# Will this change to a Trainium2 kernel pass its check?

The kernel runs 3 model parts in a row (gemma270, modernb, openelm) on the 8 cores of one Trainium2 chip. It is written with Tile and Bass and kept as a source tree under src/, which a build step joins into one file. The check builds it, runs it in the instruction-level simulator with the race detector on, and compares the outputs with a reference. The source before the change passes.

## The change

~~~diff
--- a/src/schedule.py
+++ b/src/schedule.py
@@ -131,7 +131,9 @@
     score, soft, mix = ({i: partial(f, k, l, of[i], i) for i in of} for f in (attn.score, attn.soft, attn.mix))
     scale, turn = ({i: partial(f, k, l, i) for i in of} for f in (attn.scale, attn.turn))
     score[0](), score[1](), soft[0](), soft[1]()
-    scale[0](), turn[0](), score[2](), soft[2]()
+    scale[0](), turn[0]()
+    beat(k, 4, 20)
+    score[2](), soft[2]()
     scale[1](), score[3](), turn[1](), mix[0](), soft[3]()
     scale[2](), score[4](), turn[2](), mix[1](), soft[4]()
     scale[3](), mix[2](), turn[3](), scale[4](), mix[3](), turn[4]()
@@ -152,15 +154,16 @@
         rows.turn(k, tokens, bank)
         k.x.gather("y0" + tokens.g.name, (k.g.y0[:, tokens.g.first : tokens.g.first + tokens.n, :], tokens.rows[:], "R p f -> S R p f", {}))
     constants(k)
-    beat(k, 3, 26)
+    beat(k, 3, 30)
     k.stream.send(behind=[k.m.own, k.m.halo])
     m_attn.clear(k)
     for n in (HALO, OWN):
         m_norm.stats(k, n)
     m_norm.center(k, HALO)
-    beat(k, 3, 10)
+    beat(k, 3, 14)
     m_norm.center(k, OWN)
     m_norm.residual(k)
+    beat(k, 3, 8)
     m_qkv.keys(k, w)
     m_qkv.queries(k, w)
     m_qkv.values(k, w, 0)
~~~

## Review

The diff adds or enlarges calls of beat in src/schedule.py, with k, a second argument 3 or 4 and a count. Where is beat defined, and which other lines in src/ call it or name the pulse it may use?

~~~text
$ grep -rnE 'beat|pulse|Pulse' src
src/schedule.py:3:from src.common.pulse import beat
src/schedule.py:60:    beat(k, 3, 10)
src/schedule.py:155:    beat(k, 3, 26)
src/schedule.py:161:    beat(k, 3, 10)
src/schedule.py:173:    beat(k, 0, 16)
src/common/pulse.py:3:def beat(k, bank, count):
src/common/pulse.py:5:    with Section(k, "pulse") as s:
~~~

The grep showed beat defined at src/common/pulse.py:3, opening a Section named pulse, with four calls in src/schedule.py before the change, on banks 3 and 0. What does beat write, in which bank, on which engine, and does anything depend on count?

~~~text
$ cat -n src/common/pulse.py | sed -n '1,12p'
1	from src.common.arena import wide
2	from src.common.order import Section
3	def beat(k, bank, count):
4	    nc, c, bank = k.nc, k.c, k.arena.bank[bank]
5	    with Section(k, "pulse") as s:
6	        out = wide(bank, [128])
7	        for _ in range(count):
8	            mm = nc.tensor.matmul(out, c.ident(), c.ones[:], start=True, stop=True)
9	        s.pe(mm)
10	        s.ends(pe=[c.eye, c.ones, bank])
~~~

The pulse file showed that beat issues count tensor matmuls into the view wide(bank, [128]), reads c.ident() and c.ones, and ends with c.eye, c.ones and the bank as pe. Which tiles of src/schedule.py surround the changed calls, and what order do the score, scale, turn and mix steps have?

~~~text
$ cat -n src/schedule.py | sed -n '110,185p'
110	        norm.gained(k, "g1", a, pl.norm[1])
111	    proj.down(k, l, b, w, range(2, 5))
112	    k.stream.free(w.down)
113	    if l == 0:
114	        norm.pre(k, "g1", a, DOWN[A][2])
115	    norm.post(k, f"g{l}_down", b, DOWN[B], pl.norm[6 + l])
116	    if l == 0:
117	        send_kv(k, 1, a, k.gw[1])
118	        norm.gained(k, "g1", b, pl.norm[1])
119	        norm.pre(k, "g1", b, DOWN[B][2])
120	        query.project(k, 1, a, k.gw[1])
121	def send_kv(k, l, t, w):
122	    pl = k.g
123	    kv.project(k, l, t, w)
124	    k.x.gather(
125	        f"g{l}{t.g.name}",
126	        (pl.keys[l][t.g][:].rearrange("p r e n -> p r (e n)"), t.ks[:].rearrange("p e n -> p (e n)"), "R p f -> S p R f", {}),
127	        (pl.vals[l][t.g][:], t.vs[:], "R (c p) f -> S (R p) c f", {"p": 16}),
128	    )
129	def attend(k, l, a, b, w):
130	    pl, of = k.g, {i: t for t in (a, b) for i in t.g.tiles}
131	    score, soft, mix = ({i: partial(f, k, l, of[i], i) for i in of} for f in (attn.score, attn.soft, attn.mix))
132	    scale, turn = ({i: partial(f, k, l, i) for i in of} for f in (attn.scale, attn.turn))
133	    score[0](), score[1](), soft[0](), soft[1]()
134	    scale[0](), turn[0](), score[2](), soft[2]()
135	    scale[1](), score[3](), turn[1](), mix[0](), soft[3]()
136	    scale[2](), score[4](), turn[2](), mix[1](), soft[4]()
137	    scale[3](), mix[2](), turn[3](), scale[4](), mix[3](), turn[4]()
138	    proj.out(k, l, a, w)
139	    mix[4]()
140	    norm.post(k, f"g{l}_out", a, OUT[A], pl.norm[2 + l])
141	    norm.gained(k, f"g{l}_out", a, pl.norm[4 + l])
142	    proj.out(k, l, b, w)
143	    norm.pre(k, f"g{l}_out", a, OUT[A][2])
144	def modernb(k):
145	    nc, pl, w = k.nc, k.m, k.mw
146	    a, b = (k.g.tok[g] for g in GROUPS)
147	    enter.pick(k, a, 8, 32)
148	    enter.pick(k, b, 40, 32)
149	    enter.hand(k, 4)
150	    enter.receive(k)
151	    for tokens, bank in ((a, 5), (b, 6)):
152	        rows.turn(k, tokens, bank)
153	        k.x.gather("y0" + tokens.g.name, (k.g.y0[:, tokens.g.first : tokens.g.first + tokens.n, :], tokens.rows[:], "R p f -> S R p f", {}))
154	    constants(k)
155	    beat(k, 3, 26)
156	    k.stream.send(behind=[k.m.own, k.m.halo])
157	    m_attn.clear(k)
158	    for n in (HALO, OWN):
159	        m_norm.stats(k, n)
160	    m_norm.center(k, HALO)
161	    beat(k, 3, 10)
162	    m_norm.center(k, OWN)
163	    m_norm.residual(k)
164	    m_qkv.keys(k, w)
165	    m_qkv.queries(k, w)
166	    m_qkv.values(k, w, 0)
167	    m_attn.score(k)
168	    m_qkv.values(k, w, 1)
169	    k.stream.free(w.k, w.q, w.v)
170	    k.stream.send()
171	    for i in range(3):
172	        m_attn.soft(k, i)
173	    beat(k, 0, 16)
174	    for i in range(3):
175	        m_attn.turn(k, i)
176	    m_attn.mix(k)
177	    m_out.project(k, w)
178	    k.stream.free(w.o)
179	    k.stream.send()
180	    m_mlp.gate(k, w)
181	    k.stream.free(w.gate, w.up)
182	    k.stream.send(2)
183	    m_mlp.down(k, w)
184	    k.stream.free(w.down)
185	def store_y0(k, g):
~~~

The pulse file's first lines import wide from src/common/arena.py and Section from src/common/order.py. How does the arena place bank 3 and bank 4 in memory, how many bytes or tiles share a bank, and what does wide return?

~~~text
$ cat -n src/common/arena.py | sed -n '1,60p'
1	from concourse import mybir
2	F32, BF16 = mybir.dt.float32, mybir.dt.bfloat16
3	WIDTH = {F32: 4, BF16: 2}
4	P = 128
5	MAP = {
6	    "const": (0, 4 * 1024),
7	    "wire": (4 * 1024, 32 * 1024),
8	    "work": (36 * 1024, 44 * 1024),
9	    "side": (80 * 1024, 18 * 1024),
10	    "cache": (98 * 1024, 10 * 1024),
11	    "ring": (108 * 1024, 99 * 1024 + 512),
12	}
13	PSUM = (2, 2, 1, 1, 1, 1)
14	class Shelf:
15	    def __init__(self, arena, name):
16	        self.arena, self.name = arena, name
17	        first, size = MAP[name]
18	        self.first, self.at, self.end = arena.base + first, arena.base + first, arena.base + first + size
19	    def reopen(self):
20	        self.at = self.first
21	    def put(self, name, shape, dtype=BF16):
22	        size = WIDTH[dtype]
23	        for n in shape[1:]:
24	            size *= n
25	        here = self.at
26	        self.at = here + (size + 31) // 32 * 32
27	        assert self.at <= self.end, f"shelf {self.name} is full at {name}: {self.at - self.end} bytes over"
28	        return self.arena.at(name, shape, dtype, here)
29	class Arena:
30	    def __init__(self, nc):
31	        self.nc = nc
32	        total = max(first + size for first, size in MAP.values())
33	        self.base = (nc.sbuf_base + 63) // 64 * 64
34	        nc.alloc_sbuf_tensor("slab", [P, self.base - nc.sbuf_base + total], mybir.dt.uint8)
35	        self.shelf = {name: Shelf(self, name) for name in MAP}
36	        self.bank = []
37	        for size in PSUM:
38	            tensor = nc.alloc_psum_tensor(f"psum{len(self.bank)}", [P, 512 * size], F32)
39	            self.bank += [Bank(tensor, i) for i in range(size)]
40	    def at(self, name, shape, dtype, offset):
41	        return self.nc.alloc_sbuf_tensor_at(name, list(shape), dtype, offset=offset)
42	class Bank:
43	    def __init__(self, psum, i):
44	        self.psum, self.first = psum, 512 * i
45	    def __getitem__(self, _):
46	        return self.psum[:]
47	def wide(bank, dims, at=0):
48	    return cut(bank.psum[:, bank.first + at :], dims)
49	def half(bank, dims):
50	    return cut(bank.psum[:, bank.first : bank.first + 512].bitcast(BF16), dims)
51	def cut(ap, dims):
52	    size = 1
53	    for n in dims:
54	        size *= n
55	    ap = ap[:, :size]
56	    if len(dims) == 1:
57	        return ap
58	    names = "abcde"[: len(dims)]
59	    return ap.rearrange(f"p ({' '.join(names)}) -> p {' '.join(names)}", **dict(zip(names, dims)))
~~~

The pulse file's lines 5, 9 and 10 use Section, s.pe and s.ends from src/common/order.py. What do those calls make the scheduler order, and are the matmuls of a beat before the last one covered by any dependency?

~~~text
$ cat -n src/common/order.py | sed -n '1,60p'
1	LANES = ("pe", "act", "dve", "pool", "load")
2	SETS = 2
3	class Lanes:
4	    def __init__(self, tc):
5	        self.sets = [{lane: tc.alloc_semaphore(f"s{i}_{lane}") for lane in LANES} for i in range(SETS)]
6	        self.turn = 0
7	    def next(self):
8	        self.turn += 1
9	        return self.sets[self.turn % SETS]
10	class Section:
11	    def __init__(self, k, name):
12	        self.k, self.name = k, name
13	        self.count, self.seen, self.table = dict.fromkeys(LANES, 0), {}, {}
14	    def __enter__(self):
15	        self.sems = self.k.lanes.next()
16	        self.guard = self.k.tc.tile_critical(name=self.name, done=self.table)
17	        self.guard.__enter__()
18	        return self
19	    def __exit__(self, *error):
20	        return self.guard.__exit__(*error)
21	    def mark(self, lane, inst, by=1):
22	        inst.then_inc(self.sems[lane], by)
23	        self.count[lane] += by
24	        return lane, self.count[lane]
25	    def pe(self, inst):
26	        return self.mark("pe", inst)
27	    def act(self, inst):
28	        return self.mark("act", inst)
29	    def dve(self, inst):
30	        return self.mark("dve", inst)
31	    def pool(self, inst):
32	        return self.mark("pool", inst)
33	    def load(self, inst):
34	        return self.mark("load", inst, 16)
35	    def wait(self, engine, *points):
36	        for lane, n in points:
37	            if self.seen.get((id(engine), lane), 0) < n:
38	                self.seen[id(engine), lane] = n
39	                engine.wait_ge(self.sems[lane], n)
40	    def done(self, point, *tensors):
41	        lane, n = point
42	        listed = {t[:].tensor.name: t[:] for t in tensors}
43	        self.table.setdefault((self.sems[lane], n), []).extend(listed.values())
44	    def ends(self, **lanes):
45	        for lane in LANES:
46	            if self.count[lane]:
47	                self.done((lane, self.count[lane]), *lanes.pop(lane, ()))
48	        assert not lanes, f"{self.name}: no marks on {list(lanes)}"
~~~

Order lines 5 to 9 showed two semaphore sets taken alternately, and line 16 opens tile_critical with done=self.table; ordering of earlier matmuls in a beat was not shown there. Since each added beat shifts which set later Sections take, where does the library define tile_critical and its clearing or waiting?

~~~text
$ grep -rnE 'tile_critical|done_table|critical_done|\bdone\b.*(:|=)|sem_clear|clear_sem' lib/concourse
(library or docs, not printed)
~~~

The grep pointed to lib/concourse/tile_rust.pyi lines 849 to 854 for tile_critical with its done table. What does the signature's comment say of the order between sections, the clearing of reused semaphores, and memory missing from done?

~~~text
$ cat -n lib/concourse/tile_rust.pyi | sed -n '846,925p'
(library or docs, not printed)
~~~

The stub showed that tile_critical accepts done but no comment on order, clearing or memory missing from done. The docs may hold the rules: which lines of docs/ speak of done= and of a semaphore being reused by a later tile_critical section?

~~~text
$ grep -rnE 'done=|reus.*semaphore|semaphore.*reus|semaphore.*(later|next|another|other) (section|body|tile_critical)|critical.*clear|clear.*critical' docs
(library or docs, not printed)
~~~

The grep pointed to docs/trainium-docs/programming-models/02-tile.md lines 118 to 160, where values count from the section's entry and sections may share a semaphore. On what conditions may sections share one, and what must the kernel order itself when semaphore sets alternate?

~~~text
$ cat -n docs/trainium-docs/programming-models/02-tile.md | sed -n '116,166p'
(library or docs, not printed)
~~~

The Tile page, lines 145 to 162, showed for sections with done= that the values of a listed semaphore count from section entry, that this core's increments wait for the count of the previous section sharing the semaphore, and that later code which depends on what the body did with a tile in done= waits for the value given there; so parity is likely ordered. Open is live data: the diff's beats overwrite banks 4 and 3 between steps, with columns 0 to 127 written. Which lines of src/ take which bank?

~~~text
$ grep -rnE 'bank\[|bank\(|^[A-Z_, ]*(OUT|DOWN|SCORE|SOFT|TURN|MIX|BANK|SUM|QKV|PV)[A-Z_, ]* = ' src
src/modernb/norm.py:18:    x, stat, flat, h, bank = pl.raw[n], pl.stat[n], pl.flat[n], pl.h, k.arena.bank[NORM[n]]
src/modernb/norm.py:29:    nc, pl, bank = k.nc, k.m, k.arena.bank[RESIDUAL]
src/modernb/config.py:10:KEYS, TURNED = (0, 1, 2), (3, 4, 5)
src/modernb/config.py:13:SCORE, TURN = (2, 3, 6), (4, 5, 7)
src/modernb/config.py:14:MIX, OUT, MEAN, SUMS = 0, 5, 6, 4
src/modernb/config.py:16:DOWN, ROWS = 7, 5
src/modernb/mlp.py:9:    banks = [k.arena.bank[i] for i in GATE]
src/modernb/mlp.py:33:    by, br = (k.arena.bank[i] for i in (DOWN, ROWS))
src/modernb/attn.py:10:    banks = [k.arena.bank[i] for i in SCORE]
src/modernb/attn.py:20:    nc, pl, bank, p = k.nc, k.m, k.arena.bank[SCORE[i]], k.m.p[i]
src/modernb/attn.py:30:    nc, pl, c, bank, p, diag = k.nc, k.m, k.c, k.arena.bank[TURN[i]], k.m.p[i], k.m.diag[i]
src/modernb/attn.py:49:    nc, pl, bank = k.nc, k.m, k.arena.bank[MIX]
src/modernb/enter.py:33:    banks = [k.arena.bank[i] for i in banks]
src/modernb/enter.py:53:    nc, pl, bank = k.nc, k.m, k.arena.bank[bank]
src/modernb/qkv.py:9:    raw, rot = ([k.arena.bank[i] for i in banks] for banks in (KEYS, TURNED))
src/modernb/qkv.py:32:    raw, rot = (k.arena.bank[i] for i in QUERY)
src/modernb/qkv.py:52:    banks = [k.arena.bank[i] for i in VALS[tile]]
src/modernb/out.py:9:    by, bm, bs = (k.arena.bank[i] for i in (OUT, MEAN, SUMS))
src/schedule.py:55:    gains.turn(k, pl.norm, bank[2])
src/schedule.py:56:    gains.turn(k, pl.knorm, bank[2])
src/schedule.py:57:    gains.turn(k, pl.qnorm, bank[2])
src/schedule.py:69:        gains.turn(k, g, bank[(0, 2, 6)[i % 3]])
src/gemma/proj.py:13:    nc, n, bank = k.nc, t.n, k.arena.bank[banks[0][0]]
src/gemma/norm.py:16:    (by, _), (bs, at) = ((k.arena.bank[i], at) for i, at in banks[:2])
src/gemma/norm.py:28:    bank = k.arena.bank[i]
src/gemma/query.py:10:    banks = [k.arena.bank[i] for i in QUERY[t.g]]
src/gemma/query.py:36:    nc, c, n, bank = k.nc, k.c, t.n, k.arena.bank[ROWS[t.g]]
src/gemma/config.py:19:SCORE = ((2,), (0,), (2,), (0,), (2, 4))
src/gemma/config.py:20:TURN = (5, 6)
src/gemma/config.py:21:MIX = 7
src/gemma/config.py:22:OUT = {A: ((4, 0), (4, 320), (7, 256)), B: ((5, 0), (6, 0), (6, 256))}
src/gemma/config.py:24:DOWN = {A: ((4, 0), (7, 0), (7, 256)), B: ((0, 0), (1, 0), (1, 256))}
src/gemma/kv.py:10:    bk, bv, bs = (k.arena.bank[i] for i in KV[t.g])
src/gemma/attn.py:9:    banks, n = [k.arena.bank[i] for i in SCORE[b]], 128 * (2 * b + 2)
src/gemma/attn.py:53:    banks = [k.arena.bank[i] for i in TURN]
src/gemma/attn.py:74:    vals, pt, bank = pl.vals[l], pl.pt[b % 2], k.arena.bank[MIX]
src/gemma/rows.py:5:    nc, n, bank = k.nc, t.n, k.arena.bank[bank]
src/gemma/gate.py:9:    banks = [k.arena.bank[j] for j in GATE[t.g][i]]
src/gemma/gate.py:21:    bg, bu = (k.arena.bank[j] for j in GATE[t.g][i])
src/gemma/load.py:40:    nc, n, bank = k.nc, t.n, k.arena.bank[ENTER[t.g][0]]
(60 lines in all)
~~~

The grep gave gemma SCORE, OUT and DOWN entries on bank 4 and modernb norm.py lines 18 and 29 on NORM and RESIDUAL, cut off at 40 of 60 lines. The added beat on bank 3 follows m_norm.residual: which banks are NORM and RESIDUAL, and where are c.eye, c.ones and the other tables set?

~~~text
$ grep -rnE 'NORM\b.* = |RESIDUAL.* = |^[A-Z, ]*(QUERY|KV|ENTER|GATE|ROWS|VALS)[A-Z, ]* = |\beye\b|\.ones\b|def ident|reopen\(|[^f] attend\(|modernb\(' src
src/modernb/norm.py:27:        s.ends(dve=[x, stat, flat, h, bank, pl.norm.cols], pe=[flat, c.eye, bank])
src/modernb/norm.py:36:        s.ends(pe=[pl.own, k.c.eye, bank], act=[pl.x, bank])
src/modernb/config.py:8:NORM = {HALO: 4, OWN: 5}
src/modernb/config.py:9:RESIDUAL = 6
src/modernb/config.py:11:QUERY = (6, 7)
src/modernb/config.py:12:VALS = ((0, 1), (4, 5))
src/modernb/config.py:15:GATE = (0, 1, 2, 3)
src/modernb/config.py:16:DOWN, ROWS = 7, 5
src/modernb/mlp.py:45:        s.ends(pe=[w.down, pl.hid, pl.y, c.eye, by, br], dve=[pl.x, pl.y, pl.rows, by, br])
src/modernb/attn.py:18:        s.ends(pe=[c.eye, pl.band, pl.q, pl.k, *banks])
src/modernb/attn.py:42:        s.ends(dve=[pl.soft[i], diag, c.eye], pe=[p, diag, bank], act=[*pl.pt, bank])
src/modernb/plan.py:7:        k.arena.shelf["work"].reopen()
src/modernb/enter.py:46:        s.ends(dve=[*pl.turns.values(), pl.cos, pl.sin, *banks], pe=[*pl.turns.values(), c.eye, *banks])
src/modernb/enter.py:61:        s.ends(pe=[pl.odd, k.c.eye, bank], dve=[pl.hand, bank])
src/modernb/out.py:27:            pe=[w.o, pl.mix, pl.xb, pl.sq, c.ones, by, bm, bs],
src/schedule.py:32:            modernb(k)
src/schedule.py:88:    attend(k, l, a, b, w)
src/schedule.py:144:def modernb(k):
src/gemma/norm.py:25:        s.ends(pe=[t.sq, c.ones, bs], act=[bs, t.rs, c.epsilon], dve=[by, t.rs, t.y, t.x, k.g.norm.cols])
src/gemma/norm.py:33:        s.ends(pe=[t.sq, c.ones, bank], act=[bank, t.rs, c.epsilon], dve=[t.y, t.rs, t.h])
src/gemma/query.py:41:                mm = nc.tensor.matmul(rows[:, b : b + 1], t.qsq[:, e, b].rearrange("p h a -> p (h a)"), c.ones[:, 0:1], start=e == 0, stop=e == 1)
src/gemma/query.py:43:        s.ends(pe=[t.qsq, c.ones, bank], act=[bank, t.rq, c.epsilon])
src/gemma/config.py:15:ENTER = {A: (0, 2, 4), B: (5, 6, 7)}
src/gemma/config.py:16:KV = {A: (5, 6, 4), B: (0, 1, 7)}
src/gemma/config.py:17:QUERY = {A: (2, 3), B: (5, 6)}
src/gemma/config.py:18:ROWS = {A: 4, B: 7}
src/gemma/config.py:23:GATE = {A: ((0, 1), (2, 3)), B: ((4, 7), (5, 6), (0, 1), (2, 3))}
src/gemma/kv.py:38:            pe=[w.k, w.v, t.h, t.ksq, c.ones, bk, bv, bs],
src/gemma/attn.py:26:        s.ends(pe=[t.q, *seen, c.eye, pl.causal, *banks])
src/gemma/attn.py:49:        s.ends(dve=[stat, c.eye, diag])
src/gemma/rows.py:13:        s.ends(pe=[t.h, k.c.eye, bank], dve=[t.x, t.h, t.rows, bank])
src/gemma/load.py:48:        s.ends(pe=[t.rows, k.c.eye, bank], dve=[t.x, bank])
src/gemma/load.py:60:        s.ends(pe=[t.turns, k.c.eye, bank], dve=[t.cos, t.sin, bank])
src/common/arena.py:19:    def reopen(self):
src/common/gains.py:35:        s.ends(pe=[g.raw, k.c.eye, bank], dve=[g.cols, bank])
src/common/stream.py:19:            self.shelf.reopen()
src/common/tables.py:10:    swap = np.eye(128)[(n + 64) % 128]
src/common/tables.py:11:    return np.concatenate([block, turn, swap, swap + np.eye(128)], axis=1).astype(np.float32)
src/common/tables.py:29:    return np.eye(24)[:, 7::8].astype(np.float32)
src/common/tables.py:33:    return np.concatenate([np.eye(128)[120], floor.reshape(288)]).reshape(1, 416).astype(np.float32)
(68 lines in all)
~~~

The modernb config gave NORM banks 4 and 5 and RESIDUAL 6, and norm.py line 36 ends residual on its bank, so bank 3 holds neither. The gemma config gave ROWS[A] and KV[A] on bank 4; where c.eye and c.ones are set fell outside the print. Do score, soft, scale, turn or mix in src/gemma/attn.py read bank 4 across the added beat?

~~~text
$ cat -n src/gemma/attn.py | sed -n '1,80p'
1	from concourse import mybir
2	from src.common.arena import wide
3	from src.common.order import Section
4	from src.gemma.config import HALVES, HEADS, MIX, OWNER, SCORE, TURN, runs
5	ACT = mybir.ActivationFunctionType
6	ALU = mybir.AluOpType
7	AX = mybir.AxisListType
8	def spans(k, b):
9	    banks, n = [k.arena.bank[i] for i in SCORE[b]], 128 * (2 * b + 2)
10	    return banks, [wide(bank, [min(n - 1024 * i, 1024)]) for i, bank in enumerate(banks)]
11	def score(k, l, t, b):
12	    nc, pl, c, own = k.nc, k.g, k.c, b - t.g.tiles[0]
13	    banks, parts = spans(k, b)
14	    with Section(k, f"g{l}_score{b}") as s:
15	        q = [t.q[:, e, own].rearrange("p h a -> p (h a)") for e in range(HALVES)]
16	        for run in runs(b):
17	            g, width, at = OWNER[run[0]], 128 * len(run), 128 * run[0]
18	            lo, out = 16 * (run[0] - g.keys[0]), parts[at // 1024][:, at % 1024 : at % 1024 + width]
19	            for e in range(HALVES):
20	                kk = pl.keys[l][g][:, :, e, lo : lo + 16 * len(run)].rearrange("p r (c a) -> p c r a", a=16)
21	                mm = nc.tensor.matmul(out, q[e], kk, start=e == 0, stop=e == 1)
22	                if run[-1] == 2 * b + 1 and e == 0:
23	                    nc.tensor.matmul(out[:, width - 256 :], c.ident(), pl.causal[:], start=False, stop=False)
24	        s.pe(mm)
25	        seen = [pl.keys[l][g] for g in dict.fromkeys(OWNER[run[0]] for run in runs(b))]
26	        s.ends(pe=[t.q, *seen, c.eye, pl.causal, *banks])
27	def soft(k, l, t, b):
28	    nc, pl, own, n = k.nc, k.g, b - t.g.tiles[0], 128 * (2 * b + 2)
29	    p, stat, (banks, parts) = pl.p[b % 2], pl.stat[b % 2], spans(k, b)
30	    rq, (floor, top, rest) = t.rq[:, own : own + 1], (stat[:, i : i + 1] for i in range(3))
31	    with Section(k, f"g{l}_soft{b}") as s:
32	        for part, best in zip(parts, (top, rest)):
33	            topped = s.dve(nc.vector.tensor_reduce(best, part, AX.X, ALU.max))
34	        s.wait(nc.vector, topped)
35	        if len(parts) > 1:
36	            s.wait(nc.vector, s.dve(nc.vector.tensor_tensor(top, top, rest, ALU.max)))
37	        s.wait(nc.scalar, s.dve(nc.vector.scalar_tensor_tensor(floor, top, -1.0, rq, ALU.mult, ALU.mult)))
38	        for i, part in enumerate(parts):
39	            s.act(nc.scalar.activation(p[:, 1024 * i : min(n, 1024 * i + 1024)], part, ACT.Exp, bias=floor, scale=rq, accum_out=stat[:, 3 + i : 4 + i]))
40	        s.ends(dve=[*banks, stat, t.rq], act=[*banks, p, stat, t.rq])
41	def scale(k, l, b):
42	    nc, c, diag, stat = k.nc, k.c, k.g.diag[b % 2], k.g.stat[b % 2]
43	    total, rest, inv = (stat[:, 3 + i : 4 + i] for i in range(3))
44	    with Section(k, f"g{l}_scale{b}") as s:
45	        if len(SCORE[b]) > 1:
46	            s.wait(nc.vector, s.dve(nc.vector.tensor_tensor(total, total, rest, ALU.add)))
47	        s.wait(nc.vector, s.dve(nc.vector.reciprocal(inv, total)))
48	        s.dve(nc.vector.tensor_scalar(diag[:], c.ident(), inv, None, ALU.mult))
49	        s.ends(dve=[stat, c.eye, diag])
50	def turn(k, l, b):
51	    nc, pl = k.nc, k.g
52	    p, pt, diag = (a[b % 2] for a in (pl.p, pl.pt, pl.diag))
53	    banks = [k.arena.bank[i] for i in TURN]
54	    with Section(k, f"g{l}_turn{b}") as s:
55	        copied = []
56	        for i, run in enumerate(runs(b)):
57	            out = wide(banks[i % 2], [len(run), 128])
58	            if i > 1:
59	                s.wait(nc.tensor, copied[i - 2])
60	            for j, kt in enumerate(run):
61	                mm = nc.tensor.matmul(out[:, j, :], p[:, 128 * kt : 128 * kt + 128], diag[:], start=True, stop=True)
62	            turned = s.pe(mm)
63	            dst = pt[:, run[0] : run[-1] + 1, :]
64	            if i % 2:
65	                s.wait(nc.vector, turned)
66	                copied.append(s.dve(nc.vector.tensor_copy(dst, out)))
67	            else:
68	                s.wait(nc.scalar, turned)
69	                copied.append(s.act(nc.scalar.activation(dst, out, ACT.Copy)))
70	        lanes = {"dve": [pt, banks[1]]} if len(copied) > 1 else {}
71	        s.ends(pe=[p, diag, *banks[: len(copied)]], act=[pt, banks[0]], **lanes)
72	def mix(k, l, t, b):
73	    nc, pl, own = k.nc, k.g, b - t.g.tiles[0]
74	    vals, pt, bank = pl.vals[l], pl.pt[b % 2], k.arena.bank[MIX]
75	    with Section(k, f"g{l}_mix{b}") as s:
76	        out = wide(bank, [HALVES, HEADS, 32])
77	        for e in range(HALVES):
78	            for kt in range(2 * b + 2):
79	                v = vals[OWNER[kt]][:, kt - OWNER[kt].keys[0], e::2]
80	                mm = nc.tensor.matmul(out[:, e].rearrange("p h a -> p (h a)"), v, pt[:, kt, :], start=kt == 0, stop=kt == 2 * b + 1)
~~~

The attn.py lines showed that score and soft take banks from SCORE, turn takes TURN, mix takes MIX, and scale uses SBUF stat and diag; bank 4 is reached by tile 4, whose score comes after the added beat. The start of c.eye and c.ones and the body of src/schedule.py lines 75 to 109 stay unread. Does the changed kernel pass the check?

## Verdict

1. The change adds a beat on bank 4 in attend and a beat of 8 on bank 3 before m_qkv.keys, and enlarges two others. A beat overwrites columns 0 to 127 of its bank.
2. Bank 4, later users: SCORE[4] is (2, 4), and score[4] follows the beat; OUT[A] follows too. Steps 0 to 3 start in banks 2, 0, 5, 6 and 7; score[2] takes 768 columns, the last 256 of them in bank 3, and score[3] takes 1024, the last 512 of them in bank 1, so none reads bank 4 across the beat.
3. Bank 4, earlier users: ROWS[A] and KV[A] name it. query.py line 43 lists that bank for PE and ACT, with t.rq as the result, so the beat waits. Schedule lines 75 to 109 are unread, but old score[4] already overwrote the bank inside attend.
4. Bank 3: NORM is 4 and 5, RESIDUAL is 6; keys use banks 0 to 5 afterwards. Bank 3 is listed by the beat, so keys likely wait.
5. Semaphore sets: three added Sections per the two beats (attend likely runs twice) shift the alternation. The Tile page says that with done= the values of a listed semaphore count from entry and this core's increments wait for the previous section's count, so an earlier section's count likely satisfies no wait; these waits point to earlier sections, so likely no cycle.
6. Open: the first writes of c.eye and c.ones were not read; earlier beats use both. Weighed as small. The heaviest risk, live data in bank 4, comes out safe.

Forecast: passes.

## The check

~~~text
tile_stack_gemma270_modernb_openelm.py: 37 modules, 1761 lines
Relative error of output 0 in the simulator: 5.856e-03
Relative error of output 1 in the simulator: 6.640e-03
Relative error of output 2 in the simulator: 7.022e-03
1 passed
~~~

## What the pass rests on

The check answered that the changed kernel passes, with errors between 5.856e-03 and 7.022e-03. Lines left unread in src/schedule.py bear on the choice of what to break, because they come before attend and use bank 4. Who runs before attend at line 88, and does any of it leave a value in bank 4 that is read later?

~~~text
$ cat -n src/schedule.py | sed -n '50,112p'
50	    enter.small(k, pid[nc.sync])
51	    cache.small(k)
52	    consts.build(k)
53	    for g in GROUPS:
54	        load.enter(k, pl.tok[g])
55	    gains.turn(k, pl.norm, bank[2])
56	    gains.turn(k, pl.knorm, bank[2])
57	    gains.turn(k, pl.qnorm, bank[2])
58	    for g in GROUPS:
59	        norm.gained(k, "g0", pl.tok[g], pl.norm[0])
60	    beat(k, 3, 10)
61	    for g in GROUPS:
62	        norm.pre(k, "g0", pl.tok[g], (ENTER[g][2], 0))
63	    load.angles(k, pl.tok[A])
64	    load.mask(k)
65	def constants(k):
66	    bank = k.arena.bank
67	    enter.angles(k, (0, 2))
68	    for i, g in enumerate((k.m.norm, k.m.norm2, k.e.norm, k.e.norm2, k.e.qnorm, k.e.knorm)):
69	        gains.turn(k, g, bank[(0, 2, 6)[i % 3]])
70	    cache.angles(k, 1)
71	    cache.constants(k)
72	def gemma(k, l):
73	    nc, pl, w = k.nc, k.g, k.gw[l]
74	    a, b = (pl.tok[g] for g in GROUPS)
75	    if l == 0:
76	        send_kv(k, l, a, w)
77	        load.angles(k, b)
78	        query.project(k, l, a, w)
79	    send_kv(k, l, b, w)
80	    query.project(k, l, b, w)
81	    for t in (a, b):
82	        query.roots(k, l, t)
83	    k.stream.free(w.k, w.v, w.q)
84	    k.stream.send(behind=[pl.keys[l][B], pl.vals[l][B]])
85	    if l == 0:
86	        matrices.build(k)
87	        enter.mask(k)
88	    attend(k, l, a, b, w)
89	    k.stream.free(w.o)
90	    k.stream.send()
91	    norm.post(k, f"g{l}_out", b, OUT[B], pl.norm[2 + l])
92	    norm.gained(k, f"g{l}_out", b, pl.norm[4 + l])
93	    gate.multiply(k, l, a, w, 0)
94	    norm.pre(k, f"g{l}_out", b, OUT[B][2])
95	    gate.multiply(k, l, a, w, 1)
96	    nc.scalar.preload_act_table_set("gelu_apprx_tanh_and_others")
97	    gate.multiply(k, l, b, w, 0)
98	    for t in (a, b):
99	        for i in range(t.g.turns):
100	            gate.gelu(k, l, t, i)
101	            if t is b and i < 3:
102	                gate.multiply(k, l, b, w, i + 1)
103	    k.stream.free(w.gate, w.up)
104	    k.stream.send(1)
105	    nc.scalar.preload_act_table_set("natural_log_exp_and_others")
106	    proj.down(k, l, a, w)
107	    proj.down(k, l, b, w, range(2))
108	    norm.post(k, f"g{l}_down", a, DOWN[A], pl.norm[6 + l])
109	    if l == 0:
110	        norm.gained(k, "g1", a, pl.norm[1])
111	    proj.down(k, l, b, w, range(2, 5))
112	    k.stream.free(w.down)
~~~

Gemma config lines 15 to 24 gave the bank tables one by one in greps; the key tiles and groups that score and runs use were not printed. Which tiles belong to groups A and B, and what do runs return for tile 4, whose score in bank 4 is the nearest value for a misplaced beat to overwrite?

~~~text
$ cat -n src/gemma/config.py | sed -n '1,50p'
1	D, CH = 640, 5
2	HEADS, HALVES = 4, 2
3	HT = 16
4	EPS = 1e-6
5	class Group:
6	    def __init__(self, name, first, count, turns):
7	        self.name, self.first, self.n = name, first, count
8	        self.turns = turns
9	        self.tiles = range(first // 32, (first + count) // 32)
10	        self.keys = range(first // 16, (first + count) // 16)
11	A, B = Group("a", 0, 64, 2), Group("b", 64, 96, 4)
12	GROUPS = (A, B)
13	OWNER = [g for g in GROUPS for _ in g.keys]
14	EACH = 4
15	ENTER = {A: (0, 2, 4), B: (5, 6, 7)}
16	KV = {A: (5, 6, 4), B: (0, 1, 7)}
17	QUERY = {A: (2, 3), B: (5, 6)}
18	ROWS = {A: 4, B: 7}
19	SCORE = ((2,), (0,), (2,), (0,), (2, 4))
20	TURN = (5, 6)
21	MIX = 7
22	OUT = {A: ((4, 0), (4, 320), (7, 256)), B: ((5, 0), (6, 0), (6, 256))}
23	GATE = {A: ((0, 1), (2, 3)), B: ((4, 7), (5, 6), (0, 1), (2, 3))}
24	DOWN = {A: ((4, 0), (7, 0), (7, 256)), B: ((0, 0), (1, 0), (1, 256))}
25	def runs(b):
26	    tiles = list(range(2 * b + 2))
27	    return [tiles[i : i + 4] for i in range(0, len(tiles), 4)]
~~~

The pass printed relative errors of three outputs but no bound. A misplaced beat would write a product of c.ident() and c.ones, so its effect depends on the value of ones and on the bound. Does check.log, in this output, print the tolerance or assertion for the relative error?

~~~text
$ grep -rnE '[Rr]elative error|toler|assert' check.log
(not printed)
~~~

The pulse lines showed a matmul of c.ident() with c.ones[:], and no line printed yet gives the value stored in ones or its first write. Which lines of src/ set ones and eye, with what value and shape, and where is ident defined?

~~~text
$ grep -rnE 'self\.(ones|eye)|c\.(ones|eye) =|ident\b.*(=|:)|memset' src
src/modernb/attn.py:15:                nc.tensor.matmul(ps, c.ident(), pl.band[:], start=True, stop=False)
src/modernb/attn.py:36:            s.wait(nc.tensor, s.dve(nc.vector.tensor_scalar(diag[:, j, :], c.ident(), inv[:, j : j + 1], None, ALU.mult)))
src/modernb/attn.py:46:        s.pool(nc.gpsimd.memset(pt[:64], 0.0))
src/modernb/enter.py:24:        nc.gpsimd.memset(pl.odd[:], 0.0)
src/modernb/enter.py:25:        nc.gpsimd.memset(pl.q[:], 0.0)
src/gemma/attn.py:23:                    nc.tensor.matmul(out[:, width - 256 :], c.ident(), pl.causal[:], start=False, stop=False)
src/common/consts.py:9:        self.eye = put("c_eye", [P, P])
src/common/consts.py:10:        self.ones = put("c_ones", [P, P])
src/common/consts.py:12:    def ident(self, n=P):
src/common/consts.py:13:        return self.eye[:n, :n]
src/common/consts.py:20:        ones = s.pool(nc.gpsimd.memset(c.ones[:], 1.0))
src/common/consts.py:24:            last = nc.gpsimd.memset(c.epsilon[:, i : i + 1], eps)
src/common/pulse.py:8:            mm = nc.tensor.matmul(out, c.ident(), c.ones[:], start=True, stop=True)
src/openelm/mlp.py:45:            mm = nc.tensor.matmul(flat, c.ident(), pl.parts[:, r, :], start=r == 0, stop=r == 7)
src/openelm/attn.py:28:        s.wait(nc.tensor, s.dve(nc.vector.tensor_scalar(pl.diag[:], c.ident(COLS), pl.m[:], None, ALU.mult)))
src/openelm/cache.py:25:        nc.gpsimd.memset(pl.q2[:], 0.0)
src/openelm/cache.py:26:        nc.gpsimd.memset(pl.hid[:], 0.0)
src/openelm/cache.py:27:        s.pool(nc.gpsimd.memset(pl.keys[:, :, :, ROWS:], 0.0))
~~~

The grep showed ones filled with 1.0 in src/common/consts.py line 20, so a beat writes 1.0 into 128 columns. Schedule lines 75 to 91 set the order around attend, and config line 19 puts tile 4 in banks 2 and 4. Does the check fail when the same beat stands between score[4] and soft[4]?

The safety rests on the place of the beat on bank 4: it stands before score[4], the first step of attend that puts a live value there. Moved between score[4] and soft[4], the beat leaves 1.0 in the columns that hold the scores of key tile 8 for query tile 4. Score and beat keep their order on PE, and Tile's listed waits still order soft behind them, so no race should appear; soft then reads finite but false scores, part of the causal mask vanishes, and the outputs should miss the reference.

~~~diff
--- a/src/schedule.py
+++ b/src/schedule.py
@@ -132,10 +132,11 @@
     scale, turn = ({i: partial(f, k, l, i) for i in of} for f in (attn.scale, attn.turn))
     score[0](), score[1](), soft[0](), soft[1]()
     scale[0](), turn[0]()
-    beat(k, 4, 20)
     score[2](), soft[2]()
     scale[1](), score[3](), turn[1](), mix[0](), soft[3]()
-    scale[2](), score[4](), turn[2](), mix[1](), soft[4]()
+    scale[2](), score[4]()
+    beat(k, 4, 20)
+    turn[2](), mix[1](), soft[4]()
     scale[3](), mix[2](), turn[3](), scale[4](), mix[3](), turn[4]()
     proj.out(k, l, a, w)
     mix[4]()
~~~

Wrong values: the build and the race detector accept the kernel, all 8 cores finish, and the comparison with the reference fails on at least output 0, with finite errors well above 5.856e-03.

~~~text
tile_stack_gemma270_modernb_openelm.py: 37 modules, 1762 lines
Relative error of output 0 in the simulator: 7.558e-02
Relative error of output 1 in the simulator: 6.640e-03
Relative error of output 2 in the simulator: 7.022e-03
E   AssertionError: relative error 7.558288e-02 > 2e-2 in output 0
E   assert 0.07558288124119385 < 0.02
1 failed
~~~

## Why

In src/gemma/config.py, SCORE lists banks 2 and 4 for tile 4, and in src/schedule.py the added beat on bank 4 stands before score[4]. By src/gemma/attn.py, that score starts each of its matmul groups afresh, so soft[4] reads scores rather than the 1.0 that a beat leaves in 128 columns. With the same beat moved between score[4] and soft[4], output 0 rose from 5.856e-03 to 7.558e-02, above the bound of 2e-2, while the printed errors of outputs 1 and 2 stayed unchanged. The runs do not isolate the beats on bank 3, the counts, or the shifted alternation of semaphore sets in src/common/order.py. In these runs, attend held with no beat on bank 4 between score[4] and soft[4], and failed with one there.

Read before the verdict: src/common/pulse.py:1-12, src/schedule.py:110-185, src/common/arena.py:1-60, src/common/order.py:1-60, lib/concourse/tile_rust.pyi:846-925, docs/trainium-docs/programming-models/02-tile.md:116-166, src/gemma/attn.py:1-80.
